# Will this change to a Trainium2 kernel pass its check?

The kernel runs 3 model parts in a row (fnetl, yuan, dsdec) on the 8 cores of one Trainium2 chip. It is written with Tile and Bass and kept as a source tree under src/, which a build step joins into one file. The check builds it, runs it in the instruction-level simulator with the race detector on, and compares the outputs with a reference. The source before the change passes.

## The change

~~~diff
--- a/src/common/layout.py
+++ b/src/common/layout.py
@@ -1,11 +1,15 @@
 from src.common.stream import Load
 def cols(block):
     return slice(128 * block, 128 * block + 128)
-def load(kit, place, name, pieces=1):
+def load(kit, place, name, pieces=1, first=0):
     a, src = kit.arena[place], kit.ins[name]
-    blocks = src.shape[0] // 128
-    whole, step = src[:, :].rearrange("(k p) f -> p k f", k=blocks), blocks // pieces
-    return [Load(place, a, a[:, i : i + step, :], whole[:, i : i + step, :]) for i in range(0, blocks, step)]
+    blocks = a.shape[1]
+    whole, step = src[:, :].rearrange("(k p) f -> p k f", p=128), blocks // pieces
+    keys = [f"{place}:{i}" for i in range(pieces)] if pieces > 1 else [place]
+    return [
+        Load(key, a, a[:, i : i + step, :], whole[:, first + i : first + i + step, :])
+        for key, i in zip(keys, range(0, blocks, step))
+    ]
 def paired(first, second):
     return [one for pair in zip(first, second) for one in pair]
 
--- a/src/common/plan.py
+++ b/src/common/plan.py
@@ -60,15 +60,17 @@
     "X1B1": ("W2", 4480, (128, 4, 80), bf),
     "VB": ("W7", 0, (128, 8, 80), bf),
     "Y0T": ("W8", 0, (128, 8, 80), bf),
-    "Y0G": ("F", 8192, (80, 8, 1024), bf),
+    "Y0G": ("D", 0, (80, 8, 1024), bf),
     "SUM0": ("H", 2048, (128, 8, 320), bf),
     "SUM1": ("H", 7168, (128, 8, 320), bf),
     "OUT0": ("OUT", 0, (128, 8, 320), bf),
     "OUT1": ("OUT", 5120, (128, 8, 320), bf),
     "IN0": ("IN", 0, (128, 8, 320), bf),
     "IN1": ("IN", 5120, (128, 8, 320), bf),
-    "WG": ("A", 0, (128, 16, 688), bf),
-    "WU": ("A", 22016, (128, 16, 688), bf),
+    "GATE0": ("A", 0, (128, 8, 688), bf),
+    "UP0": ("A", 11008, (128, 8, 688), bf),
+    "GATE1": ("A", 22016, (128, 8, 688), bf),
+    "UP1": ("A", 33024, (128, 8, 688), bf),
     "WQ": ("B", 0, (128, 16, 256), bf),
     "WK": ("B", 8192, (128, 16, 256), bf),
     "WV": ("B", 16384, (128, 16, 256), bf),
@@ -96,10 +98,9 @@
     "SG": ("W9", 0, (128, 2, 320), bf),
     "Y1T0": ("W8", 0, (128, 8, 40), bf),
     "Y1T1": ("W8", 640, (128, 8, 40), bf),
-    "Y1G0": ("D", 0, (40, 8, 1024), bf),
-    "Y1G1": ("B", 0, (40, 8, 1024), bf),
+    "Y1G": ("B", 0, (40, 8, 2, 1024), bf),
     "Y1R0": ("W11", 0, (128, 1024), bf),
-    "Y1R1": ("W11", 2048, (128, 1024), bf),
+    "Y1R1": ("OUT", 8192, (128, 1024), bf),
     "XM": ("W11", 0, (128, 16, 24), bf),
     "P240": ("W7", 0, (128, 8, 24), bf),
     "P241": ("W7", 384, (128, 8, 24), bf),
--- a/src/dsdec/loads.py
+++ b/src/dsdec/loads.py
@@ -1,6 +1,6 @@
 from src.common import layout
 from src.common.stream import Load
-from src.dsdec.config import HID, KC, MINE, TILES
+from src.dsdec.config import HID, KC, TILES
 def sequence(kit, b):
     a, ins = kit.arena, kit.ins
     whole = ins["dsdec_lat_past"][b].rearrange("(p t) c -> p t c", t=TILES)
@@ -14,13 +14,12 @@
 def latent(kit, place, name):
     return Load(place, kit.arena[place], kit.arena[place][:], kit.ins[name][:, :, :].rearrange("(k p) h e -> p k (h e)", k=KC))
 def early(kit):
-    a, ins, out = kit.arena, kit.ins, sequence(kit, 0) + angles(kit)
+    a, ins, out = kit.arena, kit.ins, angles(kit)
     out += [latent(kit, "WUK", "dsdec_w_uk"), latent(kit, "WUV", "dsdec_w_uv")]
     out += layout.load(kit, "WQ3", "dsdec_w_q") + layout.load(kit, "WKV", "dsdec_w_kv")
     return out + [Load("GCR", a["GCR"], a["GCR"][:, :], ins["dsdec_g_c"][:].unsqueeze(0).to_broadcast([3, 512]))]
 def plan(kit):
-    a, ins = kit.arena, kit.ins
-    out = sum((sequence(kit, b) for b in range(1, MINE)), [])
+    a, ins, out = kit.arena, kit.ins, sequence(kit, 2)
     src = ins["dsdec_w_o"]
     out += [Load("WO3", a["WO3"], a["WO3"][:, h, :], src[128 * h : 128 * h + 128, :]) for h in range(2)]
     out += layout.paired(layout.load(kit, "WG3", "dsdec_w_gate", 4), layout.load(kit, "WU3", "dsdec_w_up", 4))
--- a/src/dsdec/stage_cache.py
+++ b/src/dsdec/stage_cache.py
@@ -1,7 +1,7 @@
 from concourse import mybir
 from src.common.constants import IDENT, TURN_D
 from src.common.layout import cols
-from src.dsdec.config import KC, MINE, TILES
+from src.dsdec.config import KC, TILES
 ALU, BF = mybir.AluOpType, mybir.dt.bfloat16
 FED_AFTER = 4
 def turn_tiles(kit, banks, jobs, **fed):
@@ -18,17 +18,19 @@
         line, engine = (kit.dve, nc.vector) if n % 2 else (kit.act, nc.scalar)
         copy = nc.vector.tensor_copy if n % 2 else nc.scalar.copy
         pe.hold(engine, pe.tick(ins))
-        if n == FED_AFTER:
+        if fed and n == FED_AFTER:
             kit.stream.feed(**fed, after=(pe, pe.n))
         left.append((line, line.tick(copy(dst, out))))
-def turn_first(kit):
+def turn(kit, b, fill=0):
     a, pe, act, dve = kit.arena, kit.pe, kit.act, kit.dve
-    with kit.section("dsdec_turn") as s:
-        turn_tiles(kit, (3, 5, 6, 7), sequence_jobs(kit, 0), until="GCR")
+    with kit.section(f"dsdec_turn{b}") as s:
+        turn_tiles(kit, (4, 7, 5, 6), sequence_jobs(kit, b))
+        if fill:
+            kit.fill(s, 3, fill)
         s.last()
-        s.ends(pe, *a.get("LAT0", "ROT0", "CB"))
-        s.ends(act, *a.get("LATT0", "ROTT0"))
-        s.ends(dve, *a.get("LATT0", "ROTT0"))
+        s.ends(pe, *a.get(f"LAT{b}", f"ROT{b}", "CB"))
+        s.ends(act, *a.get(f"LATT{b}", f"ROTT{b}"))
+        s.ends(dve, *a.get(f"LATT{b}", f"ROTT{b}"))
         s.ends_all(pe, act, dve)
 def run(kit):
     nc, a, pe, act, dve = kit.nc, kit.arena, kit.pe, kit.act, kit.dve
@@ -40,11 +42,11 @@
         m3, cos = a["M3"][:64, 0:64], a["TURN3"][:64, 0:1]
         dve.tick(nc.vector.scalar_tensor_tensor(m3, a["CB"][:64, IDENT : IDENT + 64], cos, a["M3"][:64, 64:128], ALU.mult, ALU.add))
         jobs = [(a["WUKT"][:, h, :], [a["WUK"][:, k, 128 * h : 128 * h + 128] for k in range(KC)], 128) for h in range(2)]
-        turn_tiles(kit, range(8), sum((sequence_jobs(kit, b) for b in range(1, MINE)), jobs), size=16.2)
+        turn_tiles(kit, range(7), jobs + sequence_jobs(kit, 2), size=16.2)
         s.last()
-        s.ends(pe, *a.get("WUK", "LAT1", "ROT1", "LAT2", "ROT2", "CB"))
-        s.ends(act, *a.get("WUKT", "LATT1", "ROTT1", "LATT2", "ROTT2"))
-        s.ends(dve, *a.get("WUKT", "LATT1", "ROTT1", "LATT2", "ROTT2", "QP", "M3", "TURN3"))
+        s.ends(pe, *a.get("WUK", "LAT2", "ROT2", "CB"))
+        s.ends(act, *a.get("WUKT", "LATT2", "ROTT2"))
+        s.ends(dve, *a.get("WUKT", "LATT2", "ROTT2", "QP", "M3", "TURN3"))
         s.ends_all(pe, act, dve)
 def sequence_jobs(kit, b):
     a, jobs = kit.arena, []
--- a/src/fnetl/stage_ffn.py
+++ b/src/fnetl/stage_ffn.py
@@ -47,7 +47,7 @@
 def down(kit, s, filled, folds):
     nc, a, pe, act, dve = kit.nc, kit.arena, kit.pe, kit.act, kit.dve
     free = []
-    kit.stream.hold(nc.tensor, "WD1")
+    kit.stream.hold(nc.tensor, "WD1:0", "WD1:1")
     for m in range(KD):
         banks = (2 * m % 8, 2 * m % 8 + 1)
         if m >= 4:
--- a/src/fnetl/stage_norm.py
+++ b/src/fnetl/stage_norm.py
@@ -25,7 +25,7 @@
             ins = nc.tensor.transpose(rows[:, 128 * m : 128 * m + 128], a["Y0T"][:, m, :], a["CB"][:, :128])
         pe.hold(nc.scalar, pe.tick(ins))
         act.tick(nc.scalar.copy(a["Y0R"][:ROWS, :], rows))
-        kit.fill(s, 4, 12)
+        kit.fill(s, 4, 26)
         s.ends(act, a["Y0R"])
         s.last()
         s.ends(pe, *a.get("CB", "IDF", "X1R", "VB", "SQ", "SQ2", "ONES_B", "Y0T"))
--- a/src/fnetl/stage_rows.py
+++ b/src/fnetl/stage_rows.py
@@ -11,7 +11,7 @@
         own = kit.ins["fnetl_x"][bass.ds(rank * ROWS, ROWS), :]
         mask = constants.own_mask(kit, rank * 128)
         constants.start_vectors(kit, nc.scalar, [Load("XO", a["XO"], a["XO"][:ROWS, :], own), mask])
-        kit.stream.feed(until="WU1")
+        kit.stream.feed(until="WU1:1")
         nc.scalar.preload_act_table_set(norm.TABLES)
         identity = constants.cast_tables(kit)
         full = dft.own_sums(kit, identity, lambda: constants.turn_vectors(kit, 0))
--- a/src/schedule.py
+++ b/src/schedule.py
@@ -21,7 +21,8 @@
 def run(tc, ins, outs):
     kit = Kit(tc, ins, outs)
     kit.stream.plan(
-        fnetl_loads.plan(kit), yuan_loads.plan(kit), dsdec_loads.early(kit), yuan_loads.down(kit), dsdec_loads.plan(kit)
+        fnetl_loads.plan(kit), yuan_loads.plan(kit), dsdec_loads.sequence(kit, 1), dsdec_loads.sequence(kit, 0),
+        yuan_loads.gate_up(kit, 1), dsdec_loads.early(kit), yuan_loads.down(kit), dsdec_loads.plan(kit),
     )
     fnetl(kit)
     yuan(kit)
@@ -31,10 +32,9 @@
     return (gather(flat(kit.arena[f"{name}{part}"]), kit.arena[f"IN{part}"][:]) for part in range(2))
 def scatter_parts(kit):
     return (scatter(kit.arena[f"OUT{part}"][:], kit.arena[f"SUM{part}"][:]) for part in range(2))
-def store(kit, out, rows, engine):
-    out = out.rearrange("(r p) f -> p r f", r=8)
-    for _ in kit.exchange.on_root([engine.engine]):
-        engine.dma_start(out, rows)
+def store(kit, out, rows):
+    for _ in kit.exchange.on_root([mybir.EngineType.SP]):
+        kit.nc.sync.dma_start(out, rows)
 def fnetl(kit):
     a, exchange = kit.arena, kit.exchange
     stage_rows.run(kit, kit.nc.scalar.partition_id())
@@ -46,16 +46,16 @@
         stage_norm.run(kit)
         exchange.send(gather(flat(a["ZR"]), a["GZ"][:]), gather(a["LNZ"][:, 40:80], a["RATEZ"][:]))
 def yuan(kit):
-    nc, a, exchange, send = kit.nc, kit.arena, kit.exchange, kit.exchange.send
-    with exchange.over(*a.get("Y0G", "SUM0", "SUM1", "IN0", "IN1", "RATE")):
+    a, exchange, send = kit.arena, kit.exchange, kit.exchange.send
+    with exchange.over(*a.get("SUM0", "SUM1", "IN0", "IN1", "RATE")):
         stage_attention.run(kit)
-        send(to_root(a["Y0R"][:80, :], a["Y0G"][:], lambda r: a["Y0G"][:, r, :]))
         send(*scatter_parts(kit))
+        stage_cache.turn(kit, 1, fill=10)
         yuan_norm.run(kit)
         exchange.start(*halves(kit, "H2T"), gather(a["LNR"][:, 80:120], a["RATE"][:]))
-        stage_cache.turn_first(kit)
+        stage_cache.turn(kit, 0)
         exchange.arrive(block=True)
-    store(kit, kit.outs[0][:, :], a["Y0G"][:], nc.gpsimd)
+    yuan_ffn.first(kit)
     yuan_ffn.run(kit)
     last_rows = [gather(flat(a[f"P24{part}"]), a[f"GX{part}"][:]) for part in range(2)]
     rows = [scatter(a[f"OUT{part}"][:], a[f"IN{part}"][:]) for part in range(2)]
@@ -68,17 +68,16 @@
     send(scatter_tokens(a["QS"][:], a["GQ"][:]))
     stage_finish.run(kit, 0)
     kit.tc.no_sync_barrier()
-    rows = [to_root(a[f"Y1R{h}"][:40, :], a[f"Y1G{h}"][:], lambda r, h=h: a[f"Y1G{h}"][:, r, :]) for h in range(2)]
-    contexts = [scatter_rows(a["CTX"][32 * b : 32 * b + 16, :], a["GC"][8 * b : 8 * b + 8]) for b in range(3)]
-    with kit.exchange.over(a["Y1G0"], *(part.dst for part in contexts)):
-        send(rows[0])
-        stage_attend.run(kit)
-        store(kit, kit.outs[1][:, :1024], a["Y1G0"][:], nc.sync)
-        send(*contexts)
+    stage_attend.run(kit)
+    send(*(scatter_rows(a["CTX"][32 * b : 32 * b + 16, :], a["GC"][8 * b : 8 * b + 8]) for b in range(3)))
     stage_finish.run(kit, 1)
     stage_out.run(kit)
-    send(gather(flat(a["OS"]), a["GO"][:]), rows[1])
-    store(kit, kit.outs[1][:, 1024:], a["Y1G1"][:], nc.sync)
+    y0, y1 = a["Y0G"], a["Y1G"]
+    rows = [to_root(a["Y0R"][:80, :], y0[:], lambda r: y0[:, r, :])]
+    rows += [to_root(a[f"Y1R{h}"][:40, :], y1[:, :, h], lambda r, h=h: y1[:, r, h, :]) for h in range(2)]
+    send(gather(flat(a["OS"]), a["GO"][:]), *rows)
+    store(kit, kit.outs[0][:, :].rearrange("(r p) f -> p r f", r=8), y0[:])
+    store(kit, kit.outs[1][:, :].rearrange("(r p) (h f) -> p r h f", r=8, h=2), y1[:])
     dsdec_ffn.run(kit)
     send(*(to_root(flat(a[f"FS{part}"]), a[f"IN{part}"][:], lambda r, part=part: a[f"IN{part}"][:, r, 0:192]) for part in range(2)))
     dsdec_finish.run(kit)
--- a/src/yuan/attend.py
+++ b/src/yuan/attend.py
@@ -128,8 +128,7 @@
     turned = heads[1].turned_leave(full, dve, nc.vector)
     pe.hold(nc.scalar, mixed)
     act.hold(nc.tensor, act.tick(nc.scalar.copy(a["MIX"][:, 0, :], a.bank(MIXED[0], T))))
-    pe.hold(nc.gpsimd, mixed)
-    kit.pool.tick(nc.gpsimd.nop())
+    kit.stream.hold(nc.tensor, "WO")
     for m in range(AHEAD // 2):
         output(0, m)
     dve.hold(nc.tensor, turned)
--- a/src/yuan/loads.py
+++ b/src/yuan/loads.py
@@ -12,8 +12,10 @@
     for place, name in (("WK", "yuan_w_k"), ("WQ", "yuan_w_q"), ("WV", "yuan_w_v")):
         out += layout.load(kit, place, name)
     out += angles(kit) + layout.load(kit, "WO", "yuan_w_o")
-    out += layout.paired(layout.load(kit, "WG", "yuan_w_gate", 4), layout.load(kit, "WU", "yuan_w_up", 4))
-    return out
+    return out + gate_up(kit, 0)
+def gate_up(kit, half):
+    gate, up = (layout.load(kit, f"{place}{half}", name, 2, 8 * half) for place, name in (("GATE", "yuan_w_gate"), ("UP", "yuan_w_up")))
+    return layout.paired(gate, up)
 def down(kit):
     wd, src = kit.arena["WDN"], kit.ins["yuan_w_down"]
     out = [Load("WDN", wd, wd[:, k, :], src[128 * k : 128 * k + 128, :]) for k in range(5)]
--- a/src/yuan/prepare.py
+++ b/src/yuan/prepare.py
@@ -22,9 +22,8 @@
 def turn_angles(kit, banks):
     nc, a, pe, dve = kit.nc, kit.arena, kit.pe, kit.dve
     with kit.section("yuan_angles") as s:
-        kit.fill(s, 7, 12)
+        kit.fill(s, 7, 33)
         kit.stream.feed(13.6, after=(pe, pe.n))
-        kit.fill(s, 7, 21)
         turned = []
         for c, bank in enumerate(banks):
             out = a.bank(bank, 320)
--- a/src/yuan/stage_ffn.py
+++ b/src/yuan/stage_ffn.py
@@ -4,35 +4,54 @@
 from src.yuan.config import FT, KD, LATE, ROWS, T
 SILU, MULT = mybir.ActivationFunctionType.Silu, mybir.AluOpType.mult
 BANKS = ((0, 1), (2, 3), (4, 5), (6, 7))
+AHEAD = 2
 SHORT = FT[-1][1]
+def outputs(kit, m):
+    count, up_from = FT[m][1], 64 if FT[m][1] <= 64 else 0
+    gate, up = (kit.arena.bank(bank, T) for bank in BANKS[m % 4])
+    return gate[:count, :], up[up_from : up_from + count, :]
+def products(kit, m, quarter):
+    a, (first, count), per = kit.arena, FT[m], KD // 4
+    half, at = quarter // 2, per * (quarter % 2)
+    got = a[f"IN{half}"][:].rearrange("p r (k t) -> p r k t", k=KD // 2)
+    for k in range(at, at + per):
+        for out, name in zip(outputs(kit, m), ("GATE", "UP")):
+            ins = kit.nc.tensor.matmul(
+                out, a[f"{name}{half}"][:, k, first : first + count], got[:, :, k, :],
+                start=quarter == 0 and k == 0, stop=quarter == 3 and k == at + per - 1,
+            )
+    return ins
+def first(kit):
+    pe = kit.pe
+    with kit.section("yuan_ffn_first") as s:
+        for m in range(AHEAD):
+            products(kit, m, 0)
+            ins = products(kit, m, 1)
+        pe.tick(ins)
+        s.last()
+        s.ends(pe, *kit.arena.get("IN0", "GATE0", "UP0"))
+        s.ends_all(pe)
 def run(kit):
     nc, a, pe, act, dve = kit.nc, kit.arena, kit.pe, kit.act, kit.dve
     with kit.section("yuan_ffn") as s:
-        parts = [a[f"IN{part}"][:].rearrange("p r (k t) -> p r k t", k=KD // 2) for part in range(2)]
         made = []
-        def outputs(m):
-            count, up_from = FT[m][1], 64 if FT[m][1] <= 64 else 0
-            gate, up = (a.bank(bank, T) for bank in BANKS[m % 4])
-            return gate[:count, :], up[up_from : up_from + count, :]
-        def products(m, part):
-            first, count = FT[m]
-            for k in range(KD // 2):
-                for out, name in zip(outputs(m), ("WG", "WU")):
-                    ins = nc.tensor.matmul(
-                        out, a[name][:, KD // 2 * part + k, first : first + count], parts[part][:, :, k, :],
-                        start=part == 0 and k == 0, stop=part == 1 and k == KD // 2 - 1,
-                    )
-            return ins
-        for m in range(4):
-            ins = products(m, 0)
-            if m == 0:
-                kit.stream.feed(until="WO3", after=(pe, pe.tick(ins)))
-        for m, (first, count) in enumerate(FT):
+        kit.stream.feed(until="WO3", after=(kit.pool, kit.pool.tick(nc.gpsimd.nop())))
+        for m in range(AHEAD, 4):
+            products(kit, m, 0)
+            products(kit, m, 1)
+        for quarter in (2, 3):
+            kit.stream.hold(nc.tensor, f"GATE1:{quarter - 2}", f"UP1:{quarter - 2}")
+            for m in range(4 if quarter == 2 else 1):
+                ins = products(kit, m, quarter)
+        for m, (_, count) in enumerate(FT):
             if m >= 4:
                 dve.hold(nc.tensor, made[m - 4])
-                products(m, 0)
-            full = pe.tick(products(m, 1))
-            (gate, up), scaled, gated = outputs(m), a["GT"][:count, m % 2], a["SG"][:count, m % 2, :]
+                for quarter in range(3):
+                    products(kit, m, quarter)
+            if m:
+                ins = products(kit, m, 3)
+            full = pe.tick(ins)
+            (gate, up), scaled, gated = outputs(kit, m), a["GT"][:count, m % 2], a["SG"][:count, m % 2, :]
             pe.hold(nc.vector, full)
             rate = a["RATE"][:count].rearrange("p r t -> p (r t)")
             over = dve.tick(nc.vector.tensor_tensor(scaled[:, 0, :], gate, rate, MULT))
@@ -45,7 +64,7 @@
             made.append(dve.tick(nc.vector.tensor_tensor(a["HID"][:count, m, :], gated, scaled[:, 1, :], MULT)))
         s.ends(act, a["GT"])
         s.ends(dve, *a.get("GT", "RATE"))
-        s.ends(pe, *a.get("IN0", "IN1", "WG", "WU"))
+        s.ends(pe, *a.get("IN0", "IN1", "GATE0", "UP0", "GATE1", "UP1"))
         kit.stream.feed(10.8, after=(pe, full))
         nc.scalar.preload_act_table_set(norm.TABLES)
         def product(blocks, outs):
--- a/src/yuan/stage_norm.py
+++ b/src/yuan/stage_norm.py
@@ -9,7 +9,7 @@
         z, total = a["ZR"][:], a.bank(2, ROWS)
         for part in range(2):
             fold.start(kit, part, z)
-        kit.fill(s, 4, 35)
+        kit.fill(s, 3, 35)
         full, scaled = [fold.receive(kit, s, part, part) for part in range(2)], []
         banks = [a.bank(part, 320).rearrange("p (m t) -> p m t", m=KZ) for part in range(2)]
         for part, bank in enumerate(banks):
@@ -26,7 +26,7 @@
             act.hold(nc.tensor, squared)
             ins = norm.column_sum(kit, total, a["SQ2"][:, m, :], first=part == 0, last=part == 1)
             if part == 0:
-                kit.fill(s, 4, 4)
+                kit.fill(s, 3, 4)
         pe.hold(nc.scalar, pe.tick(ins))
         norm.inverse_rms(kit, total, ROWS, D)
         s.ends(act, a["LNR"])
~~~

## Review

The change alters the places of Y0G, Y1G, Y1R1 and the gate and up weights. What slots and offsets does src/common/plan.py give at present?

~~~text
$ cat -n src/common/plan.py | sed -n '1,80p'
1	from concourse import mybir
2	bf, f32 = mybir.dt.bfloat16, mybir.dt.float32
3	REGIONS = {
4	    "K": 7552,
5	    "A": 44032,
6	    "B": 32768,
7	    "C": 24576,
8	    "D": 16384,
9	    "F": 27648,
10	    "H": 12288,
11	    "OUT": 10240,
12	    "IN": 10240,
13	    "W1": 2560,
14	    "W2": 6144,
15	    "W6": 4864,
16	    "W7": 1280,
17	    "W8": 1280,
18	    "W9": 1664,
19	    "W11": 4096,
20	    "W12": 768,
21	    "W13": 2304,
22	}
23	PLACES = {
24	    "CB": ("K", 0, (128, 640), bf),
25	    "ONES_B": ("K", 1280, (128, 128), bf),
26	    "IDF": ("K", 1536, (128, 128), f32),
27	    "VECB": ("K", 2048, (128, 108), bf),
28	    "YGA": ("K", 2272, (128, 16), f32),
29	    "EPS": ("K", 2336, (128, 1), f32),
30	    "TURN3": ("K", 2368, (128, 2), bf),
31	    "COS2": ("K", 2400, (128, 320), bf),
32	    "SIN2": ("K", 3040, (128, 320), bf),
33	    "M3": ("K", 3680, (128, 128), bf),
34	    "STAT": ("K", 4064, (128, 64), f32),
35	    "LNR": ("K", 4320, (128, 160), f32),
36	    "GCR": ("K", 4960, (3, 512), bf),
37	    "QP": ("K", 5984, (128, 5, 3, 32), bf),
38	    "MASK": ("K", 7488, (128, 1), f32),
39	    "ZERO": ("K", 6976, (128, 256), bf),
40	    "X": ("A", 0, (128, 5, 1024), bf),
41	    "CD": ("A", 10240, (128, 8, 1024), bf),
42	    "SD": ("A", 26624, (128, 8, 1024), bf),
43	    "CT": ("C", 0, (128, 2, 640), bf),
44	    "X1R": ("C", 0, (128, 8, 80), f32),
45	    "CTT": ("C", 2560, (128, 5, 160), bf),
46	    "PT": ("C", 4160, (128, 8, 2, 80), bf),
47	    "XO": ("C", 6720, (128, 1024), bf),
48	    "TABF": ("C", 8768, (128, 512), f32),
49	    "VECR": ("C", 10816, (128, 128), bf),
50	    "CSN": ("C", 11584, (80, 2, 4, 64), bf),
51	    "Y0R": ("W11", 2048, (128, 1024), bf),
52	    "H1": ("C", 15360, (128, 4, 640), bf),
53	    "WU1": ("D", 0, (128, 8, 512), bf),
54	    "WD1": ("D", 8192, (128, 4, 1024), bf),
55	    "FOLD": ("H", 0, (128, 4, 256), bf),
56	    "VS": ("W1", 0, (128, 8, 80), f32),
57	    "CV": ("W2", 0, (128, 8, 80), f32),
58	    "SQ": ("W2", 2560, (128, 8, 80), bf),
59	    "X1B0": ("W2", 3840, (128, 4, 80), bf),
60	    "X1B1": ("W2", 4480, (128, 4, 80), bf),
61	    "VB": ("W7", 0, (128, 8, 80), bf),
62	    "Y0T": ("W8", 0, (128, 8, 80), bf),
63	    "Y0G": ("F", 8192, (80, 8, 1024), bf),
64	    "SUM0": ("H", 2048, (128, 8, 320), bf),
65	    "SUM1": ("H", 7168, (128, 8, 320), bf),
66	    "OUT0": ("OUT", 0, (128, 8, 320), bf),
67	    "OUT1": ("OUT", 5120, (128, 8, 320), bf),
68	    "IN0": ("IN", 0, (128, 8, 320), bf),
69	    "IN1": ("IN", 5120, (128, 8, 320), bf),
70	    "WG": ("A", 0, (128, 16, 688), bf),
71	    "WU": ("A", 22016, (128, 16, 688), bf),
72	    "WQ": ("B", 0, (128, 16, 256), bf),
73	    "WK": ("B", 8192, (128, 16, 256), bf),
74	    "WV": ("B", 16384, (128, 16, 256), bf),
75	    "WO": ("B", 24576, (128, 2, 2048), bf),
76	    "WDN": ("C", 0, (128, 6, 2048), bf),
77	    "ZR": ("W12", 0, (128, 8, 40), bf),
78	    "LNZ": ("K", 4960, (128, 80), f32),
79	    "RATEZ": ("W9", 0, (128, 8, 40), f32),
80	    "CRS": ("W1", 0, (128, 2, 320), f32),
~~~

The change touches the second half of the place table too. What does the rest of src/common/plan.py place, and at which offsets?

~~~text
$ cat -n src/common/plan.py | sed -n '81,160p'
81	    "GZ": ("C", 2560, (128, 8, 320), bf),
82	    "GZC": ("C", 7680, (128, 8, 320), bf),
83	    "PTT": ("D", 0, (128, 2, 3, 320), bf),
84	    "V": ("D", 3840, (128, 3, 256), bf),
85	    "P": ("D", 5376, (128, 2, 3, 320), bf),
86	    "QK": ("D", 9216, (128, 4, 320), bf),
87	    "AB": ("D", 11776, (128, 2, 2, 320), bf),
88	    "MIX": ("D", 14336, (128, 2, 320), bf),
89	    "X2": ("W1", 0, (128, 16, 40), f32),
90	    "GT": ("W2", 0, (128, 2, 2, 320), bf),
91	    "RATE": ("W7", 0, (128, 8, 40), f32),
92	    "SQ2": ("W2", 2560, (128, 16, 40), bf),
93	    "H2T0": ("W2", 3840, (128, 8, 40), bf),
94	    "H2T1": ("W2", 4480, (128, 8, 40), bf),
95	    "HID": ("W6", 0, (128, 6, 320), bf),
96	    "SG": ("W9", 0, (128, 2, 320), bf),
97	    "Y1T0": ("W8", 0, (128, 8, 40), bf),
98	    "Y1T1": ("W8", 640, (128, 8, 40), bf),
99	    "Y1G0": ("D", 0, (40, 8, 1024), bf),
100	    "Y1G1": ("B", 0, (40, 8, 1024), bf),
101	    "Y1R0": ("W11", 0, (128, 1024), bf),
102	    "Y1R1": ("W11", 2048, (128, 1024), bf),
103	    "XM": ("W11", 0, (128, 16, 24), bf),
104	    "P240": ("W7", 0, (128, 8, 24), bf),
105	    "P241": ("W7", 384, (128, 8, 24), bf),
106	    "WG3": ("A", 0, (128, 16, 684), bf),
107	    "WU3": ("A", 21888, (128, 16, 684), bf),
108	    "LATT0": ("B", 0, (128, 4, 1024), bf),
109	    "LATT1": ("B", 8192, (128, 4, 1024), bf),
110	    "LATT2": ("B", 16384, (128, 4, 1024), bf),
111	    "ROTT0": ("B", 24576, (128, 1024), bf),
112	    "ROTT1": ("B", 26624, (128, 1024), bf),
113	    "ROTT2": ("B", 28672, (128, 1024), bf),
114	    "WQ3": ("D", 0, (128, 16, 384), bf),
115	    "WKV": ("D", 12288, (128, 16, 72), bf),
116	    "LAT0": ("F", 0, (128, 8, 512), bf),
117	    "LAT1": ("F", 8192, (128, 8, 512), bf),
118	    "LAT2": ("F", 16384, (128, 8, 512), bf),
119	    "ROT0": ("F", 24576, (128, 8, 64), bf),
120	    "ROT1": ("F", 25600, (128, 8, 64), bf),
121	    "ROT2": ("F", 26624, (128, 8, 64), bf),
122	    "WUK": ("H", 0, (128, 4, 256), bf),
123	    "WUV": ("H", 2048, (128, 4, 256), bf),
124	    "WUKT": ("B", 30720, (128, 2, 512), bf),
125	    "WO3": ("H", 4096, (128, 2, 2048), bf),
126	    "GX0": ("W2", 0, (128, 8, 192), bf),
127	    "GX1": ("W2", 3072, (128, 8, 192), bf),
128	    "X3T": ("W12", 0, (128, 16, 24), bf),
129	    "GO": ("OUT", 0, (128, 8, 384), bf),
130	    "X4": ("W1", 0, (128, 16, 24), f32),
131	    "DR": ("W2", 0, (128, 576), f32),
132	    "SQ3": ("W2", 2560, (128, 16, 24), bf),
133	    "H3T": ("W2", 3840, (128, 16, 24), bf),
134	    "PR": ("W6", 0, (128, 1040), bf),
135	    "PRT": ("W6", 2080, (128, 9, 96), bf),
136	    "CTX": ("W6", 3808, (128, 512), bf),
137	    "OS": ("W7", 0, (128, 16, 24), bf),
138	    "Y2T": ("W8", 0, (128, 16, 24), bf),
139	    "SG3": ("W9", 0, (128, 6, 24), bf),
140	    "GT3": ("W2", 0, (128, 2, 6, 24), f32),
141	    "FS0": ("W9", 576, (128, 8, 24), bf),
142	    "FS1": ("W9", 960, (128, 8, 24), bf),
143	    "HID3": ("W9", 1344, (128, 6, 24), bf),
144	    "Y2R0": ("W11", 0, (128, 1024), bf),
145	    "Y2R1": ("W11", 2048, (128, 1024), bf),
146	    "QS": ("OUT", 0, (24, 1224), bf),
147	    "GQ": ("OUT", 2464, (24, 1224), bf),
148	    "KT": ("W13", 0, (128, 3), bf),
149	    "GC": ("OUT", 6144, (24, 2, 512), bf),
150	    "GCT": ("W13", 1152, (128, 2, 4, 24), bf),
151	    "QB": ("W13", 1920, (128, 4, 24), bf),
152	    "MX3": ("W13", 2112, (128, 2, 24), bf),
153	    "LNT": ("W13", 2208, (128, 5, 3), bf),
154	    "PD": ("W13", 2240, (128, 3), bf),
155	    "LNB": ("W13", 64, (3, 512), bf),
156	}
~~~

The change gives loads new keys and a new order in the stream. How does src/common/stream.py plan, feed and hold loads?

~~~text
$ cat -n src/common/stream.py | sed -n '1,80p'
1	from collections import namedtuple
2	RING = 12
3	Load = namedtuple("Load", "key target dst src")
4	Ticket = namedtuple("Ticket", "section sem value")
5	def kilobytes(load):
6	    return load.dst.free_nbytes() / 1024
7	class Stream:
8	    def __init__(self, tc):
9	        self.nc = tc.nc
10	        self.sems = [tc.alloc_semaphore(f"stream_{i}") for i in range(RING)]
11	        self.counts = [0] * RING
12	        self.turn = 0
13	        self.section = None
14	        self.pending, self.tickets = [], {}
15	        self.side, self.side_count = tc.alloc_semaphore("stream_side"), 0
16	    def enter(self, section):
17	        self.section, self.counts, self.side_count = section, [0] * RING, 0
18	    def plan(self, *lists):
19	        for loads in lists:
20	            self.pending += loads
21	    def feed(self, size=None, *, until=None, after=None):
22	        if after:
23	            after[0].hold(self.nc.sync, after[1])
24	        if until:
25	            size = sum(map(kilobytes, self.pending[: 1 + max(i for i, x in enumerate(self.pending) if x.key == until)]))
26	        while self.pending and size >= kilobytes(self.pending[0]) - 0.01:
27	            load = self.pending.pop(0)
28	            size -= kilobytes(load)
29	            self.start(load)
30	    def aside(self, engine, loads):
31	        for load in loads:
32	            engine.dma_start(load.dst, load.src).then_inc(self.side, 16)
33	        self.side_count += 16 * len(loads)
34	        for load in loads:
35	            self.section.at(self.side, self.side_count, (load.target,))
36	            self.tickets[load.key] = [Ticket(self.section, self.side, self.side_count)]
37	    def start(self, load):
38	        engine = self.nc.sync
39	        i = self.turn % RING
40	        self.turn += 1
41	        if self.counts[i]:
42	            engine.wait_ge(self.sems[i], self.counts[i])
43	        engine.dma_start(load.dst, load.src).then_inc(self.sems[i], 16)
44	        self.counts[i] += 16
45	        self.section.at(self.sems[i], self.counts[i], (load.target,))
46	        self.tickets.setdefault(load.key, []).append(Ticket(self.section, self.sems[i], self.counts[i]))
47	    def hold(self, engine, *keys):
48	        for ticket in (t for key in keys for t in self.tickets[key]):
49	            if ticket.section is self.section:
50	                engine.wait_ge(ticket.sem, ticket.value)
~~~

The stream files a ticket for each started load under the key that the load carries, and hold waits only for tickets of the section in force; Y0G would fill D, Y1G B, and Y1R1 the end of OUT. What order of sends and stages does src/schedule.py set?

~~~text
$ cat -n src/schedule.py | sed -n '1,80p'
1	from concourse import mybir
2	from src.common.exchange import gather, scatter, scatter_rows, scatter_tokens, to_root
3	from src.common.kit import Kit
4	from src.dsdec import config as dsdec_config
5	from src.dsdec import loads as dsdec_loads
6	from src.dsdec import stage_attend, stage_cache, stage_enter, stage_out, stage_queries
7	from src.dsdec import stage_ffn as dsdec_ffn
8	from src.dsdec import stage_finish as dsdec_finish
9	from src.fnetl import config as fnetl_config
10	from src.fnetl import loads as fnetl_loads
11	from src.fnetl import stage_ffn, stage_norm, stage_rows
12	from src.yuan import config as yuan_config
13	from src.yuan import loads as yuan_loads
14	from src.yuan import prepare, stage_attention, stage_finish
15	from src.yuan import stage_ffn as yuan_ffn
16	from src.yuan import stage_norm as yuan_norm
17	def spec():
18	    return {**fnetl_config.SPEC, **yuan_config.SPEC, **dsdec_config.SPEC}
19	def flat(t):
20	    return t[:].rearrange("p m t -> p (m t)")
21	def run(tc, ins, outs):
22	    kit = Kit(tc, ins, outs)
23	    kit.stream.plan(
24	        fnetl_loads.plan(kit), yuan_loads.plan(kit), dsdec_loads.early(kit), yuan_loads.down(kit), dsdec_loads.plan(kit)
25	    )
26	    fnetl(kit)
27	    yuan(kit)
28	    dsdec(kit)
29	    assert not kit.stream.pending, kit.stream.pending[0].key
30	def halves(kit, name):
31	    return (gather(flat(kit.arena[f"{name}{part}"]), kit.arena[f"IN{part}"][:]) for part in range(2))
32	def scatter_parts(kit):
33	    return (scatter(kit.arena[f"OUT{part}"][:], kit.arena[f"SUM{part}"][:]) for part in range(2))
34	def store(kit, out, rows, engine):
35	    out = out.rearrange("(r p) f -> p r f", r=8)
36	    for _ in kit.exchange.on_root([engine.engine]):
37	        engine.dma_start(out, rows)
38	def fnetl(kit):
39	    a, exchange = kit.arena, kit.exchange
40	    stage_rows.run(kit, kit.nc.scalar.partition_id())
41	    exchange.send(*halves(kit, "X1B"))
42	    stage_ffn.run(kit)
43	    with exchange.over(*a.get("SUM0", "SUM1", "GZ", "RATEZ")):
44	        exchange.send(*scatter_parts(kit))
45	        prepare.turn_angles(kit, (4, 5))
46	        stage_norm.run(kit)
47	        exchange.send(gather(flat(a["ZR"]), a["GZ"][:]), gather(a["LNZ"][:, 40:80], a["RATEZ"][:]))
48	def yuan(kit):
49	    nc, a, exchange, send = kit.nc, kit.arena, kit.exchange, kit.exchange.send
50	    with exchange.over(*a.get("Y0G", "SUM0", "SUM1", "IN0", "IN1", "RATE")):
51	        stage_attention.run(kit)
52	        send(to_root(a["Y0R"][:80, :], a["Y0G"][:], lambda r: a["Y0G"][:, r, :]))
53	        send(*scatter_parts(kit))
54	        yuan_norm.run(kit)
55	        exchange.start(*halves(kit, "H2T"), gather(a["LNR"][:, 80:120], a["RATE"][:]))
56	        stage_cache.turn_first(kit)
57	        exchange.arrive(block=True)
58	    store(kit, kit.outs[0][:, :], a["Y0G"][:], nc.gpsimd)
59	    yuan_ffn.run(kit)
60	    last_rows = [gather(flat(a[f"P24{part}"]), a[f"GX{part}"][:]) for part in range(2)]
61	    rows = [scatter(a[f"OUT{part}"][:], a[f"IN{part}"][:]) for part in range(2)]
62	    send(*(x for pair in zip(last_rows, rows) for x in pair))
63	def dsdec(kit):
64	    nc, a, send = kit.nc, kit.arena, kit.exchange.send
65	    stage_cache.run(kit)
66	    stage_enter.run(kit)
67	    stage_queries.run(kit)
68	    send(scatter_tokens(a["QS"][:], a["GQ"][:]))
69	    stage_finish.run(kit, 0)
70	    kit.tc.no_sync_barrier()
71	    rows = [to_root(a[f"Y1R{h}"][:40, :], a[f"Y1G{h}"][:], lambda r, h=h: a[f"Y1G{h}"][:, r, :]) for h in range(2)]
72	    contexts = [scatter_rows(a["CTX"][32 * b : 32 * b + 16, :], a["GC"][8 * b : 8 * b + 8]) for b in range(3)]
73	    with kit.exchange.over(a["Y1G0"], *(part.dst for part in contexts)):
74	        send(rows[0])
75	        stage_attend.run(kit)
76	        store(kit, kit.outs[1][:, :1024], a["Y1G0"][:], nc.sync)
77	        send(*contexts)
78	    stage_finish.run(kit, 1)
79	    stage_out.run(kit)
80	    send(gather(flat(a["OS"]), a["GO"][:]), rows[1])
~~~

The place table gives Y0R at W11 2048, where Y1R1 lay before. How does src/common/exchange.py send, start, arrive and run on the root?

~~~text
$ cat -n src/common/exchange.py | sed -n '1,72p'
1	from contextlib import contextmanager
2	from typing import NamedTuple
3	from concourse import mybir
4	from concourse.libnrt import PhysicalAddress, get_dma_mask_from_physical, logical_to_physical_core_id
5	CORES = [list(range(8))]
6	ARMS = 128
7	class Part(NamedTuple):
8	    src: object
9	    dst: object
10	    form: dict
11	    slot: object = None
12	def gather(src, dst):
13	    return Part(src, dst, dict(repeat="R p f -> S p R f"))
14	def scatter(src, dst):
15	    return Part(src, dst, dict(rearrange="R p S f -> S p R f"))
16	def scatter_tokens(src, dst):
17	    return Part(src, dst, dict(rearrange="R (S b) c -> S (b R) c"))
18	def scatter_rows(src, dst):
19	    return Part(src, dst, dict(rearrange="R (S h) c -> S R h c"))
20	def to_root(src, dst, slot):
21	    return Part(src, dst, {}, slot)
22	class Exchange:
23	    def __init__(self, tc):
24	        self.tc, self.opened, self.sems, self.under_way = tc, None, [], []
25	    @contextmanager
26	    def over(self, *outs, rooted=False):
27	        outs = [out[:] for out in outs]
28	        with self.tc.collective(replica_groups=CORES, shared_outs=outs, sems=len(outs), alternate_barrier_sems=rooted) as cc:
29	            self.opened, self.sems = cc, list(cc.sems)
30	            yield
31	            assert not self.sems and not self.under_way, f"{len(self.sems)} sends are missing"
32	            self.opened = None
33	    def send(self, *parts):
34	        rooted = [part for part in parts if part.slot]
35	        if not self.opened:
36	            with self.over(*(part.dst for part in parts), rooted=len(rooted) == len(parts)):
37	                return self.send(*parts)
38	        self.start(*(part for part in parts if not part.slot))
39	        self.arrive(block=bool(rooted))
40	        if rooted:
41	            self._to_root([(part, self.sems.pop(0)) for part in rooted])
42	        self.tc.no_sync_barrier()
43	    def start(self, *parts):
44	        for part in parts:
45	            arrived = self.sems.pop(0)
46	            step = self.opened.remote_dma_broadcast_einops(part.dst, part.src, remote_sem=arrived, **part.form)
47	            self.under_way.append((part.dst, arrived, step))
48	        self.tc.no_sync_barrier()
49	    def arrive(self, *, block=False):
50	        for dst, arrived, step in self.under_way:
51	            self.opened.wait_inc(arrived, step, acquire=[dst], block_collective=block)
52	        self.under_way = []
53	    def _to_root(self, parts):
54	        cc = self.opened
55	        for arm in self.tc.SwitchCoreId([mybir.EngineType.Pool], n=ARMS):
56	            rank, root = place_of(arm)
57	            engines = get_dma_mask_from_physical(int(arm), root.phys)
58	            for part, arrived in parts:
59	                cc.remote_dma(part.slot(rank), part.src, remote_sem=arrived, pid=root.pnc, routing_id=root.rid, dma_engine_mask=engines)
60	            if rank == 0:
61	                for part, arrived in parts:
62	                    cc.wait_inc(arrived, sum(masks_to_root(arm)), acquire=[part.dst])
63	    def on_root(self, engines):
64	        for arm in self.tc.SwitchCoreId(engines, n=ARMS):
65	            if place_of(arm)[0] == 0:
66	                yield arm
67	def place_of(arm):
68	    rank = arm.logical % 8
69	    return rank, PhysicalAddress.from_phys(logical_to_physical_core_id(arm.logical - rank, arm.node_id_4))
70	def masks_to_root(arm):
71	    cores = [logical_to_physical_core_id(arm.logical + r, arm.node_id_4) for r in range(8)]
72	    return [get_dma_mask_from_physical(core, int(arm)).bit_count() for core in cores]
~~~

The yuan gate and up products are split into quarters by the change. What waits, banks and products does src/yuan/stage_ffn.py hold at present?

~~~text
$ cat -n src/yuan/stage_ffn.py | sed -n '1,76p'
1	from concourse import mybir
2	from src.common import evacuate, norm
3	from src.common.layout import cols
4	from src.yuan.config import FT, KD, LATE, ROWS, T
5	SILU, MULT = mybir.ActivationFunctionType.Silu, mybir.AluOpType.mult
6	BANKS = ((0, 1), (2, 3), (4, 5), (6, 7))
7	SHORT = FT[-1][1]
8	def run(kit):
9	    nc, a, pe, act, dve = kit.nc, kit.arena, kit.pe, kit.act, kit.dve
10	    with kit.section("yuan_ffn") as s:
11	        parts = [a[f"IN{part}"][:].rearrange("p r (k t) -> p r k t", k=KD // 2) for part in range(2)]
12	        made = []
13	        def outputs(m):
14	            count, up_from = FT[m][1], 64 if FT[m][1] <= 64 else 0
15	            gate, up = (a.bank(bank, T) for bank in BANKS[m % 4])
16	            return gate[:count, :], up[up_from : up_from + count, :]
17	        def products(m, part):
18	            first, count = FT[m]
19	            for k in range(KD // 2):
20	                for out, name in zip(outputs(m), ("WG", "WU")):
21	                    ins = nc.tensor.matmul(
22	                        out, a[name][:, KD // 2 * part + k, first : first + count], parts[part][:, :, k, :],
23	                        start=part == 0 and k == 0, stop=part == 1 and k == KD // 2 - 1,
24	                    )
25	            return ins
26	        for m in range(4):
27	            ins = products(m, 0)
28	            if m == 0:
29	                kit.stream.feed(until="WO3", after=(pe, pe.tick(ins)))
30	        for m, (first, count) in enumerate(FT):
31	            if m >= 4:
32	                dve.hold(nc.tensor, made[m - 4])
33	                products(m, 0)
34	            full = pe.tick(products(m, 1))
35	            (gate, up), scaled, gated = outputs(m), a["GT"][:count, m % 2], a["SG"][:count, m % 2, :]
36	            pe.hold(nc.vector, full)
37	            rate = a["RATE"][:count].rearrange("p r t -> p (r t)")
38	            over = dve.tick(nc.vector.tensor_tensor(scaled[:, 0, :], gate, rate, MULT))
39	            dve.tick(nc.vector.tensor_tensor(scaled[:, 1, :], up, rate, MULT))
40	            dve.hold(nc.scalar, over)
41	            act.hold(nc.vector, act.tick(nc.scalar.activation(gated, scaled[:, 0, :], SILU)))
42	            dve.chain()
43	            if m == len(FT) - 1:
44	                nc.vector.tensor_tensor(a["HID"][64 : 64 + count, m, :], gated, scaled[:, 1, :], MULT)
45	            made.append(dve.tick(nc.vector.tensor_tensor(a["HID"][:count, m, :], gated, scaled[:, 1, :], MULT)))
46	        s.ends(act, a["GT"])
47	        s.ends(dve, *a.get("GT", "RATE"))
48	        s.ends(pe, *a.get("IN0", "IN1", "WG", "WU"))
49	        kit.stream.feed(10.8, after=(pe, full))
50	        nc.scalar.preload_act_table_set(norm.TABLES)
51	        def product(blocks, outs):
52	            for m, out in zip(blocks, outs):
53	                for k in range(len(FT) - 1):
54	                    if m == 0:
55	                        dve.hold(nc.tensor, made[k])
56	                    nc.tensor.matmul(out, a["WDN"][:, k, cols(m)], a["HID"][:, k, :], start=k == 0, stop=False)
57	            if blocks[0] == 0:
58	                dve.hold(nc.tensor, made[-1])
59	            return [
60	                nc.tensor.matmul(out, a["WDN"][half, len(FT) - 1, cols(m)], a["HID"][half, len(FT) - 1, :], start=False, stop=True)
61	                for half, m, out in zip((slice(0, SHORT), slice(64, 64 + SHORT)), blocks, outs)
62	            ]
63	        def last_rows(part):
64	            act.hold(nc.vector)
65	            dve.chain()
66	            late = a[f"OUT{part}"][:, 7, :].rearrange("p (m t) -> p m t", m=8)[:, :, LATE:]
67	            dve.tick(nc.vector.tensor_tensor(a[f"P24{part}"][:], late, a["XM"][:, 8 * part : 8 * part + 8, :], mybir.AluOpType.add))
68	            s.ends(dve, a[f"P24{part}"])
69	        dve.hold(nc.tensor, made[2])
70	        kit.stream.hold(nc.tensor, "WDN")
71	        evacuate.by_receiver(kit, s, KD, (4, 5, 6, 7, 0, 1, 2, 3), product, per_part=8, tokens=ROWS, after_part=last_rows)
72	        s.last()
73	        s.ends(pe, *a.get("HID", "WDN"))
74	        s.ends(act, a["SG"])
75	        s.ends(dve, *a.get("SG", "HID", "XM"))
76	        s.ends_all(pe, act, dve)
~~~

Banks 0 to 3 now stay open between two yuan sections, and loads may move to other feed points. Hazards named: loads over live slots of A, B, D, F, H or K; lost waits at the stream; banks 0 to 3; Y0R and Y1R kept longer. The feed in yuan/stage_ffn.py moves to the section start and takes GATE1, UP1, TURN3, WUK, WUV, WQ3, WKV and GCR as well. Where do docs/ describe critical sections?

~~~text
$ grep -rnE 'tile_critical|shared_outs|block_collective' docs
(library or docs, not printed)
~~~

The schedule gives two views of one tile, Y1G, as outputs of one collective. Where in lib/ is a collective opened and are its outputs and acquires handled?

~~~text
$ grep -rnE 'shared_outs|def tile_critical|block_collective|def collective|def wait_inc' lib/concourse
(library or docs, not printed)
~~~

The schedule shows turn_first inside the yuan collective. How does turn_tiles in src/dsdec/stage_cache.py reuse banks, and why may one run leave out bank 7?

~~~text
$ cat -n src/dsdec/stage_cache.py | sed -n '1,54p'
1	from concourse import mybir
2	from src.common.constants import IDENT, TURN_D
3	from src.common.layout import cols
4	from src.dsdec.config import KC, MINE, TILES
5	ALU, BF = mybir.AluOpType, mybir.dt.bfloat16
6	FED_AFTER = 4
7	def turn_tiles(kit, banks, jobs, **fed):
8	    nc, a, pe = kit.nc, kit.arena, kit.pe
9	    left = []
10	    for n, (dst, tiles, rows) in enumerate(jobs):
11	        if n >= len(banks):
12	            line, count = left[n - len(banks)]
13	            line.hold(nc.tensor, count)
14	        width = 128 * len(tiles)
15	        out = a.bank(banks[n % len(banks)], width, rows=rows, dtype=BF)
16	        for j, tile in enumerate(tiles):
17	            ins = nc.tensor.transpose(out[:, 128 * j : 128 * j + 128], tile, a["CB"][:, :128])
18	        line, engine = (kit.dve, nc.vector) if n % 2 else (kit.act, nc.scalar)
19	        copy = nc.vector.tensor_copy if n % 2 else nc.scalar.copy
20	        pe.hold(engine, pe.tick(ins))
21	        if n == FED_AFTER:
22	            kit.stream.feed(**fed, after=(pe, pe.n))
23	        left.append((line, line.tick(copy(dst, out))))
24	def turn_first(kit):
25	    a, pe, act, dve = kit.arena, kit.pe, kit.act, kit.dve
26	    with kit.section("dsdec_turn") as s:
27	        turn_tiles(kit, (3, 5, 6, 7), sequence_jobs(kit, 0), until="GCR")
28	        s.last()
29	        s.ends(pe, *a.get("LAT0", "ROT0", "CB"))
30	        s.ends(act, *a.get("LATT0", "ROTT0"))
31	        s.ends(dve, *a.get("LATT0", "ROTT0"))
32	        s.ends_all(pe, act, dve)
33	def run(kit):
34	    nc, a, pe, act, dve = kit.nc, kit.arena, kit.pe, kit.act, kit.dve
35	    with kit.section("dsdec_prepare") as s:
36	        nc.vector.memset(a["QP"][:], 0.0)
37	        turn = nc.vector.tensor_scalar_mul(a["M3"][:64, 64:128], a["CB"][:64, TURN_D : TURN_D + 64], a["TURN3"][:64, 1:2])
38	        dve.tick(turn)
39	        dve.chain()
40	        m3, cos = a["M3"][:64, 0:64], a["TURN3"][:64, 0:1]
41	        dve.tick(nc.vector.scalar_tensor_tensor(m3, a["CB"][:64, IDENT : IDENT + 64], cos, a["M3"][:64, 64:128], ALU.mult, ALU.add))
42	        jobs = [(a["WUKT"][:, h, :], [a["WUK"][:, k, 128 * h : 128 * h + 128] for k in range(KC)], 128) for h in range(2)]
43	        turn_tiles(kit, range(8), sum((sequence_jobs(kit, b) for b in range(1, MINE)), jobs), size=16.2)
44	        s.last()
45	        s.ends(pe, *a.get("WUK", "LAT1", "ROT1", "LAT2", "ROT2", "CB"))
46	        s.ends(act, *a.get("WUKT", "LATT1", "ROTT1", "LATT2", "ROTT2"))
47	        s.ends(dve, *a.get("WUKT", "LATT1", "ROTT1", "LATT2", "ROTT2", "QP", "M3", "TURN3"))
48	        s.ends_all(pe, act, dve)
49	def sequence_jobs(kit, b):
50	    a, jobs = kit.arena, []
51	    for k in range(KC):
52	        tiles = [a[f"LAT{b}"][:, t, cols(k)] for t in range(TILES)]
53	        jobs.append((a[f"LATT{b}"][:, k, :], tiles, 128))
54	    return jobs + [(a[f"ROTT{b}"][:64, :], [a[f"ROT{b}"][:, t, :] for t in range(TILES)], 64)]
~~~

Job counts close bank reuse in turn_tiles: seven jobs on seven banks, and five on four with a hold on the copy of job 0. The docs grep pointed to 02-tile.md lines 118 to 140 on critical sections. What do engines wait for at entry?

~~~text
$ cat -n docs/trainium-docs/programming-models/02-tile.md | sed -n '82,160p'
(library or docs, not printed)
~~~

For a section with done=, 02-tile.md says that Tile holds an instruction of the body until what came earlier on its own tensors is finished, and that tensors which alloc_sbuf_tensor_at placed on shared bytes under different names count as aliases, whose accesses Tile orders where a body begins or ends and in code that is in no body; between the instructions of a body Tile adds no waits. The fill bank in the yuan norm moves from 4 to 3. Which banks do the norm, its fold and its statistics use in src/yuan/stage_norm.py?

~~~text
$ cat -n src/yuan/stage_norm.py | sed -n '1,40p'
1	from concourse import mybir
2	from src.common import fold, norm
3	from src.common.constants import vec
4	from src.yuan.config import D, KZ, LATE, ROWS
5	ACTF, ALU = mybir.ActivationFunctionType, mybir.AluOpType
6	def run(kit):
7	    nc, a, pe, act, dve = kit.nc, kit.arena, kit.pe, kit.act, kit.dve
8	    with kit.section("yuan_norm") as s:
9	        z, total = a["ZR"][:], a.bank(2, ROWS)
10	        for part in range(2):
11	            fold.start(kit, part, z)
12	        kit.fill(s, 4, 35)
13	        full, scaled = [fold.receive(kit, s, part, part) for part in range(2)], []
14	        banks = [a.bank(part, 320).rearrange("p (m t) -> p m t", m=KZ) for part in range(2)]
15	        for part, bank in enumerate(banks):
16	            pe.hold(nc.vector, full[part])
17	            gain = norm.along(vec(kit, "yuan_g_m", KZ * part, KZ), ROWS)
18	            scaled.append(dve.tick(nc.vector.tensor_tensor(a[f"H2T{part}"][:], bank, gain, ALU.mult)))
19	            s.ends(dve, a[f"H2T{part}"])
20	        for part, bank in enumerate(banks):
21	            m = slice(KZ * part, KZ * part + KZ)
22	            dve.hold(nc.scalar, scaled[part])
23	            squared = act.tick(nc.scalar.activation(a["SQ2"][:, m, :], bank, ACTF.Square))
24	            act.hold(nc.vector, squared)
25	            dve.tick(nc.vector.tensor_copy(a["X2"][:, m, :], bank))
26	            act.hold(nc.tensor, squared)
27	            ins = norm.column_sum(kit, total, a["SQ2"][:, m, :], first=part == 0, last=part == 1)
28	            if part == 0:
29	                kit.fill(s, 4, 4)
30	        pe.hold(nc.scalar, pe.tick(ins))
31	        norm.inverse_rms(kit, total, ROWS, D)
32	        s.ends(act, a["LNR"])
33	        nc.scalar.preload_act_table(ACTF.Silu)
34	        dve.chain()
35	        dve.tick(nc.vector.tensor_scalar_mul(a["XM"][:], a["X2"][:, :, LATE:], a["MASK"][:]))
36	        s.last()
37	        s.ends(pe, *a.get("ZR", "SQ2", "ONES_B", "CB"))
38	        s.ends(act, *a.get("SQ2", "EPS"))
39	        s.ends(dve, *a.get("XM", "MASK", "X2", "VECB"))
40	        s.ends_all(pe, act, dve)
~~~

The norm uses banks 0 to 2, so filler in bank 3 meets no live bank. The schedule now sends three rooted parts with two interleaved views of Y1G. The lib/ grep pointed to tile.py 727 to 806. What does an acquire in wait_inc order?

~~~text
$ cat -n lib/concourse/tile.py | sed -n '727,806p'
(library or docs, not printed)
~~~

By the docstring of wait_inc, when this core afterwards reads or writes a buffer that the peers wrote and acquire= names, that access is held until the arrivals are in. Does the check pass on the changed kernel, as the closed hazards suggest, with the strided Y1G views the point least supported?

## Verdict

1. The change splits gate and up weights, moves GATE1, UP1 and the loads from TURN3 to GCR to the yuan_ffn feed, turns sequence 1 early and sends Y0R and Y1R0 later, together with OS and Y1R1.
2. Loads: GATE1 and UP1 start at A 22016, where GATE0 and UP0 end. Tensor holds the tickets of both pieces before quarters 2 and 3. WG3 and WU3 still follow full. The other tiles of that feed lie in K, H, D, C and F; of these, yuan_ffn reads WDN, behind its own stream hold.
3. Banks 0 to 3 keep partial sums from first into yuan_ffn; no stage lies between. The norm uses 0 to 2, its filler 3. The turns have five jobs on four banks with a hold, dsdec_prepare seven jobs on seven.
4. Rows: Y0R stays at W11 2048; Y1R0 covers 0 to 2048; Y1R1 takes OUT 8192 to 10240, above GC (6144 to 8192) and GO (0 to 6144).
5. Y0G over WQ3 and WKV, and Y1G over LATT, ROTT and WUKT, are shared outputs, and by 02-tile.md, with done=, tensors that alloc_sbuf_tensor_at placed on shared bytes under different names are aliases, whose accesses Tile orders where a body begins or ends and in code that is in no body, so the ready signal likely waits for their readers.
6. The greatest risk is two interleaved Y1G views in one collective. Each view has its own wait_inc. The collective opening code was not read, so this stays open, but likely holds.

Forecast: passes.

## The check

~~~text
tile_stack_fnetl_yuan_dsdec.py: 41 modules, 1916 lines
Relative error of output 0 in the simulator: 2.731e-03
Relative error of output 1 in the simulator: 6.042e-03
Relative error of output 2 in the simulator: 7.212e-03
1 passed
~~~

## What the pass rests on

The check passed, with relative errors of 2.731e-03, 6.042e-03 and 7.212e-03, so the strided Y1G views held. The patch takes away the tensor hold on the GATE1 and UP1 tickets. Does the check then report a race, a bad read or a pass?

In src/yuan/stage_ffn.py the feed at the start of yuan_ffn begins the loads of GATE1 and UP1, and the tensor engine reads both from quarter 2 on in the same section. Tile adds no wait between instructions of one body, so kit.stream.hold on the pieces is what orders those reads after the loads. Without it the matmuls of quarter 2 should read A from byte 22016 on while it still holds bytes of CD or SD, or while the loads are writing it.

~~~diff
--- a/src/yuan/stage_ffn.py
+++ b/src/yuan/stage_ffn.py
@@ -40,7 +40,6 @@
             products(kit, m, 0)
             products(kit, m, 1)
         for quarter in (2, 3):
-            kit.stream.hold(nc.tensor, f"GATE1:{quarter - 2}", f"UP1:{quarter - 2}")
             for m in range(4 if quarter == 2 else 1):
                 ins = products(kit, m, quarter)
         for m, (_, count) in enumerate(FT):
~~~

The build should succeed and the simulator should stop in yuan_ffn, likely with a bad read of GATE1 or UP1, as the bytes were last written through another tensor; a data race on them is the second possibility.

~~~text
tile_stack_fnetl_yuan_dsdec.py: 41 modules, 1915 lines
E   concourse.bass_interp.WorkerRaceCondition: Worker process crashed during simulation: 1 (exit code 1), 2 (exit code 1), 3 (exit code 1), 4 (exit code 1), 5 (exit code 1), 6 (exit code 1), 7 (exit code 1), 8 (exit code 1)
E   Worker 1 raised bass_rust.RaceCondition: Single-core race (core 0)
E   READ(timed_kernel/GATE1_113) without proper synchronization with prior op WRITE(timed_kernel/GATE1_113) that updates stream_11 to 48, but this READ only waited on stream_11 >= 32. The prior op is SDMA packets on HWDGE queue of SP (qSPDynamicHW) engines 0,1,2,3,4,5,6,7,8,9,10,11,12,13,14,15 (#35 on engine 0).
E   Prior Instruction I-1809 :  SP DMACopy wait:S[stream_11]>=32 out=[dt.bfloat16@timed_kernel/GATE1_113_set:[[5504, 128], [688, 4], [1, 688]]] in=[dt.bfloat16@yuan_w_gate_set+704512:[[688, 128], [88064, 4], [1, 688]]] queue=qSPDynamicHW mode=Copy oob_is_err=True cce_op=AluOpType.bypass single_packet=False ant_dge_precooked=True  update:S[stream_11]+=16 layer=timed_kernel
E   Current Instruction I-1879 :  PE Matmult wait:S[DMAHOSTGEN0_88]>=64 out=[dt.float32@bank0_set:[[512, 128], [1, 320]]] in=[dt.bfloat16@timed_kernel/IN1_495_set:[[2560, 128], [320, 8], [1, 40]], dt.bfloat16@timed_kernel/GATE1_113_set:[[5504, 128], [1, 128]]] start_tensor_calc=False stop_tensor_calc=False tile_size=(128, 128) tile_position=(0, 0)  layer=timed_kernel
E   Prior WRITE AP: PhysicalAccessPattern(ap=[[5504, 128], [688, 4], [1, 688]], offset=0, dtype=dt.bfloat16, dynamic_ap_info=None, memref='timed_kernel/GATE1_113', memsetref='timed_kernel/GATE1_113_set', shape_register=None, bass_ap=None)
E   Current READ AP: PhysicalAccessPattern(ap=[[5504, 128], [1, 128]], offset=0, dtype=dt.bfloat16, dynamic_ap_info=None, memref='timed_kernel/GATE1_113', memsetref='timed_kernel/GATE1_113_set', shape_register=None, bass_ap=None)
E   Shadow view of prior WRITE:1088
E   Shadow view of current READ:241
E   Prior Instruction Traceback:
E     File "test_sim_stack_fnetl_yuan_dsdec.py", line 1161, in test_tile_stack_fnetl_yuan_dsdec
E       _rtest()
E     File "test_sim_stack_fnetl_yuan_dsdec.py", line 867, in test_tile_stack_fnetl_yuan_dsdec
E       _ret = tile_stack_fnetl_yuan_dsdec_kernel(tc, ins, outs)
E     File "src/main.py:5, in tile_stack_fnetl_yuan_dsdec_kernel
E       schedule__run(tc, ins, outs)
E     File "src/schedule.py:28, in schedule__run
E       schedule__yuan(kit)
E     File "src/schedule.py:59, in schedule__yuan
E       yuan_stage_ffn__run(kit)
E     File "src/yuan/stage_ffn.py:38, in yuan_stage_ffn__run
E       kit.stream.feed(until="WO3", after=(kit.pool, kit.pool.tick(nc.gpsimd.nop())))
E     File "src/common/stream.py:29, in feed
E       self.start(load)
E     File "src/common/stream.py:43, in start
E       engine.dma_start(load.dst, load.src).then_inc(self.sems[i], 16)
E   Current Instruction Traceback:
E     File "test_sim_stack_fnetl_yuan_dsdec.py", line 1161, in test_tile_stack_fnetl_yuan_dsdec
E       _rtest()
E     File "test_sim_stack_fnetl_yuan_dsdec.py", line 867, in test_tile_stack_fnetl_yuan_dsdec
E       _ret = tile_stack_fnetl_yuan_dsdec_kernel(tc, ins, outs)
E     File "src/main.py:5, in tile_stack_fnetl_yuan_dsdec_kernel
E       schedule__run(tc, ins, outs)
E     File "src/schedule.py:28, in schedule__run
E       schedule__yuan(kit)
E     File "src/schedule.py:59, in schedule__yuan
E       yuan_stage_ffn__run(kit)
E     File "src/yuan/stage_ffn.py:44, in yuan_stage_ffn__run
E       ins = yuan_stage_ffn__products(kit, m, quarter)
E     File "src/yuan/stage_ffn.py:19, in yuan_stage_ffn__products
E       ins = kit.nc.tensor.matmul(
E   caused by RuntimeError: in instruction I-1879: OpDebugInfo(OpDebugInfoData { op_name: None, tensorizer_id: None, filename: Some("tile_stack_fnetl_yuan_dsdec.py"), lineno: Some(1706), bass_funcname: Some("yuan_stage_ffn__products"), kernel_name: Some("test_tile_stack_fnetl_yuan_dsdec:timed_kernel"), 
E   (The other workers' errors are in this exception's `raised`, and on stderr.)
1 failed
~~~

## Why

In src/yuan/stage_ffn.py the changed kernel starts the GATE1 and UP1 loads on the SP queue inside yuan_ffn, and tensor reads both tiles from quarter 2 on in that section. By 02-tile.md, Tile adds no waits between the instructions of a tile_critical body; kit.stream.hold orders these reads. Without it, worker 1 raised a RaceCondition: a matmul read GATE1 having waited for stream_11 only to 32, while the load raises it to 48. The runs do not isolate the UP1 wait, the new places or the later row sends.

The try's forecast put a bad read first; the error was a race with GATE1's own load.

Where yuan_ffn's tensor reads used weights whose loads began in that section, the passing versions had a stream hold ahead of them, and the run without the GATE1 and UP1 hold failed.

Read before the verdict: src/common/plan.py:1-80, src/common/plan.py:81-160, src/common/stream.py:1-80, src/schedule.py:1-80, src/common/exchange.py:1-72, src/yuan/stage_ffn.py:1-76, src/dsdec/stage_cache.py:1-54, docs/trainium-docs/programming-models/02-tile.md:82-160, src/yuan/stage_norm.py:1-40, lib/concourse/tile.py:727-806.
